# Will this change to a Trainium2 kernel pass its check?

The kernel runs 3 model parts in a row (bertb, ebf, cerebras) on the 8 cores of one Trainium2 chip. It is written with Tile and Bass and kept as a source tree under src/, which a build step joins into one file. The check builds it, runs it in the instruction-level simulator with the race detector on, and compares the outputs with a reference. The source before the change passes.

## The change

~~~diff
--- a/src/bertb/ffn.py
+++ b/src/bertb/ffn.py
@@ -1,5 +1,5 @@
 from src.bertb.config import LOC, WIDE
-from src.bertb.plan import ATT, B_DOWN, B_O
+from src.bertb.plan import ATT, B_DOWN, B_O, PE_VEC
 from src.common import stream
 from src.common.mm import accumulate, pair
 from src.common.types import ACT
@@ -11,10 +11,13 @@
         return [pair(k.arena, bank, 128)[:, b] for b in range(2)]
     return [k.arena.bank(bank, 64, 384, row0=64 * b) for b in range(2)]
 def pads(k, n):
-    k.nc.gpsimd.memset(k.t["rows1"][:], 0.0).then_inc(k.s.pool, 1)
+    k.nc.gpsimd.wait_ge(k.s.pe, PE_VEC)
     for name in ("recv", "x1T", "hidT"):
         k.nc.gpsimd.memset(k.t[name][:, :, LOC:], 0.0).then_inc(k.s.pool, 1)
-    return n._replace(pool=n.pool + 4)
+    return n._replace(pool=n.pool + 3)
+def zero_rows(k, n):
+    k.nc.gpsimd.memset(k.t["rows1"][:], 0.0).then_inc(k.s.pool, 1)
+    return n._replace(pool=n.pool + 1)
 def residual(k):
     nc, s, t = k.nc, k.s, k.t
     nc.tensor.wait_ge(s.first["own"], 64)
@@ -26,12 +29,12 @@
             part = slice(384 * b, 384 * b + 384)
             accumulate(nc, ps, [(t["ident"][0:rows, 0:m], t["own"][0:rows, i, part])], stop=False)
             accumulate(nc, ps, [(t["ones"][:, 0:m], t["rows0"][:, B_O + 384 * b : B_O + 384 * b + 384])], start=False, stop=False)
-def project(k, n):
+def project(k, n, pool):
     nc, s, t = k.nc, k.s, k.t
     wo = [k.u[f"bertb_wo{h}"] for h in range(2)]
     for w in wo:
         stream.arrived(nc.tensor, s, w)
-    nc.tensor.wait_ge(s.pool, n.pool)
+    nc.tensor.wait_ge(s.pool, pool)
     for i in ORDER:
         nc.tensor.wait_ge(s.rx["mix0b" if i == 0 else "mix0a"], 16)
         for r in range(8):
--- a/src/common/consts.py
+++ b/src/common/consts.py
@@ -18,7 +18,7 @@
         ],
     )
 def load_id(nc, s, t):
-    nc.gpsimd.dma_start(out=t["pid"][:], in_=bass.AP(nc.partition_id_tensor, 0, [[0, 128], [1, 1]])).then_inc(s.first["pid"], 16)
+    nc.sync.dma_start(out=t["pid"][:], in_=bass.AP(nc.partition_id_tensor, 0, [[0, 128], [1, 1]])).then_inc(s.first["pid"], 16)
 def emit(nc, s, n, t):
     nc.vector.memset(t["rows0"][:], 0.0).then_inc(s.dve, 1)
     nc.vector.memset(t["vec_rows"][:], 0.0).then_inc(s.dve, 1)
--- a/src/schedule.py
+++ b/src/schedule.py
@@ -40,9 +40,9 @@
             cerebras(k, n, pid)
         store(tc, outs, dram, t)
 def first_loads(k):
+    consts.load_id(k.nc, k.s, k.t)
     load.first_sync(k)
     load.first_act(k)
-    consts.load_id(k.nc, k.s, k.t)
 def bertb(k, pid):
     nc, s, t = k.nc, k.s, k.t
     n = consts.emit(nc, s, Counts(), t)
@@ -56,14 +56,16 @@
     n = project.frames(k, n)
     n = project.emit(k, n)
     n = attend.emit(k, n)
+    n = ffn.pads(k, n)
     n = attend.send_segs(k, n)
     n = attend.send_rest(k, n)
-    n = ffn.pads(k, n)
+    padded = n.pool
+    n = ffn.zero_rows(k, n)
     load.late_sync(k)
     ebf_load.rows(k, n.pool)
     ffn.residual(k)
     n = vec.transpose(nc, s, n, k.arena, t["vec_rows"], t["ident"], t["vec"], 4)
-    n = ffn.project(k, n)
+    n = ffn.project(k, n, padded)
     stream.load(nc, s, [u for u in k.u.values() if bertb_plan.PE_OUT < u.after <= ebf_plan.PE_ATTEND])
     n = norms.norm_a(k, n)
     n = taps.gate(k, n)
~~~

## Review

The diff moves the pid load to nc.sync, moves ffn.pads before attend.send_segs behind a wait on s.pe for PE_VEC, and splits off zero_rows. This read asks in what order src/schedule.py issues the stages around those calls.

~~~text
$ cat -n src/schedule.py | sed -n '1,80p'
1	from contextlib import ExitStack
2	from src.bertb import attend, ffn, load, norms, output, project
3	from src.bertb import plan as bertb_plan
4	from src.cerebras import attend as cer_attend
5	from src.cerebras import fold
6	from src.cerebras import load as cer_load
7	from src.cerebras import mlp as cer_mlp
8	from src.cerebras import out as cer_out
9	from src.cerebras import output as cer_output
10	from src.cerebras import plan as cer_plan
11	from src.cerebras import project as cer_project
12	from src.common import arena as A
13	from src.common import consts, exchange, sems, stream, vec
14	from src.common.kernel import Kernel
15	from src.common.types import BF16, Counts
16	from src.ebf import attend as ebf_attend
17	from src.ebf import gate, hand, merge, mlp, norm_in, taps
18	from src.ebf import load as ebf_load
19	from src.ebf import output as ebf_output
20	from src.ebf import plan as ebf_plan
21	from src.ebf import project as ebf_project
22	def run(tc, ins, outs):
23	    nc = tc.nc
24	    with ExitStack() as stack:
25	        arena = A.Arena(nc, stack)
26	        t = consts.tensors(arena) | bertb_plan.tensors(arena) | ebf_plan.tensors(arena) | cer_plan.tensors(arena)
27	        shapes = {"y0": [1280, 768], "y1": [768, 768], "y1_all": [256, 768], "xpad": [264, 768], "pbpad": [12, ebf_plan.PB]}
28	        dram = {name: nc.dram_tensor(f"{name}_rows", shape, BF16) for name, shape in shapes.items()}
29	        k = Kernel(nc, sems.alloc(tc), t, {}, arena, ins, dram)
30	        done = {(k.s.done, 1): [dram["y0"][:]], (k.s.done, 2): [dram["y1"][:]], (k.s.done, 3): [t["y2_all0"][:]]}
31	        rest = done[k.s.done, 4] = [x[:] for name, x in t.items() if name != "y2_all0"] + [arena.psum[:]]
32	        rest += [dram[x][:] for x in ("y1_all", "xpad", "pbpad")]
33	        with tc.tile_critical(name="stack", done=done):
34	            first_loads(k)
35	            pid = nc.sync.partition_id()
36	            k.u.update(stream.place(arena, bertb_plan.units(ins) + ebf_plan.units(ins, dram["pbpad"], pid) + cer_plan.units(ins, pid)))
37	            rest += [u.tensor[:] for u in k.u.values()]
38	            n = bertb(k, pid)
39	            n = ebf(k, n, pid)
40	            cerebras(k, n, pid)
41	        store(tc, outs, dram, t)
42	def first_loads(k):
43	    load.first_sync(k)
44	    load.first_act(k)
45	    consts.load_id(k.nc, k.s, k.t)
46	def bertb(k, pid):
47	    nc, s, t = k.nc, k.s, k.t
48	    n = consts.emit(nc, s, Counts(), t)
49	    load.first_pool(k)
50	    load.rows_sync(k)
51	    load.own_sync(k, pid)
52	    vec.load(nc, s, k.ins, t["vec_rows"])
53	    cer_load.columns(k, pid)
54	    ebf_load.position_bias(k)
55	    stream.load(nc, s, [u for u in k.u.values() if u.after <= bertb_plan.PE_OUT])
56	    n = project.frames(k, n)
57	    n = project.emit(k, n)
58	    n = attend.emit(k, n)
59	    n = attend.send_segs(k, n)
60	    n = attend.send_rest(k, n)
61	    n = ffn.pads(k, n)
62	    load.late_sync(k)
63	    ebf_load.rows(k, n.pool)
64	    ffn.residual(k)
65	    n = vec.transpose(nc, s, n, k.arena, t["vec_rows"], t["ident"], t["vec"], 4)
66	    n = ffn.project(k, n)
67	    stream.load(nc, s, [u for u in k.u.values() if bertb_plan.PE_OUT < u.after <= ebf_plan.PE_ATTEND])
68	    n = norms.norm_a(k, n)
69	    n = taps.gate(k, n)
70	    n = taps.merge(k, n)
71	    before_up = n
72	    ffn.up(k, n)
73	    n = ffn.down(k, before_up)
74	    n = norms.norm_m1(k, n, bertb_plan.PE_DOWN + 1)
75	    return taps.select(k, n)
76	def ebf(k, n, pid):
77	    n = norm_in.emit(k, n)
78	    n = ebf_project.keys(k, n)
79	    n = ebf_project.values(k, n)
80	    ebf_project.send(k, n)
~~~

src/schedule.py lines 42 to 75 showed first_loads, then consts.emit, loads, project, attend.emit, send_segs, send_rest, pads, residual, transpose and project. This read asks what the constants PE_VEC and the other PE marks are in the bertb plan, and which tiles recv, x1T and hidT share memory with.

~~~text
$ cat -n src/bertb/plan.py | sed -n '1,80p'
1	from concourse import bass
2	from src.bertb.config import D, HALF, LOC, T, WIDE
3	from src.common import arena as A
4	from src.common.stream import Unit, by_chunks
5	from src.common.types import BF16, F32
6	PAD = T + 8
7	def tensors(arena):
8	    first = [
9	        ("xs", [128, 10, D], BF16, 0),
10	        ("xT", [128, 6, PAD], BF16, 15360),
11	        ("wkqv", [128, 3, 6, 192], BF16, 30816),
12	        ("ka", [128, T], BF16, 42336),
13	        ("kb", [128, T], BF16, 44896),
14	        ("qa", [128, T], BF16, 47456),
15	        ("qbn", [64, PAD], BF16, 50016),
16	        ("qb", [128, 8 * HALF], BF16, 52608),
17	        ("vab", [128, 10, 2, 128], BF16, 54080),
18	        ("recv", [128, 8, WIDE], BF16, 59200),
19	        ("rows0", [128, 2112], BF16, 62272),
20	        ("own", [120, 2, D], BF16, 67136),
21	        ("gm_bm", [120, 2, D], BF16, 70208),
22	        ("pm", [128, 12], F32, 73280),
23	        ("nm", [128, 16], BF16, 73344),
24	        ("y0a", [128, 384], BF16, 73568),
25	        ("y0b", [120, D], BF16, 75104),
26	    ]
27	    over_xs = [
28	        ("pt", [128, 4, 512], BF16, 0),
29	        ("mixa", [64, PAD], BF16, 4096),
30	        ("send", [128, 8, LOC], BF16, 6688),
31	        ("rinv", [64, 512], F32, 9632),
32	        ("kept", [64, 2, 480], F32, 11680),
33	    ]
34	    ffn = [
35	        ("zhat0", [128, 384], BF16, 15392),
36	        ("zhat1", [120, D], BF16, 16896),
37	        ("x1T", [128, 6, WIDE], BF16, 18432),
38	        ("hidT", [128, 24, WIDE], BF16, 20736),
39	        ("tmp0", [128, 384], F32, 15392),
40	        ("gm_bm0", [128, 2, 384], BF16, 33024),
41	        ("tmp1", [120, D], F32, 29952),
42	    ]
43	    return A.table(arena, A.WORK, A.END, first + over_xs + ffn)
44	PE_PROJECT, PE_ATTEND, PE_VEC, PE_OUT, PE_NORM, PE_UP, PE_DOWN, PE_END = 0, 16, 19, 22, 24, 28, 52, 57
45	ATT = {"sc": 48, "mx": 48, "nm": 16, "rw": 16, "rc": 5, "st": 50, "ex": 50, "av": 50, "mv": 5}
46	B_KQV, B_O, B_DOWN = 0, 576, 1344
47	def units(ins):
48	    wo, up, down = ins["bertb_w_o"], ins["bertb_w_up"], ins["bertb_w_down"]
49	    lo, hi = slice(0, 64), slice(64, 128)
50	    out = []
51	    for h in range(2):
52	        a = bass.AP(wo, 128 * h * D, [[D, 64], [192 * D, 4], [1, D]])
53	        b = bass.AP(wo, 64 * D, [[D, 64], [192 * D, 4], [1, D]])
54	        out.append(Unit(f"bertb_wo{h}", [128, 4, D], [(lo, a), (hi, b)], PE_NORM))
55	    for b in range(4):
56	        src = up[:, 768 * b : 768 * b + 768].rearrange("(k p) n -> p k n", p=128)
57	        out.append(Unit(f"bertb_up{b}", [128, 6, 768], by_chunks(src, 3), PE_UP + 6 * b + 6))
58	    for b in range(4):
59	        src = down[768 * b : 768 * b + 768, :].rearrange("(k p) n -> p k n", p=128)
60	        out.append(Unit(f"bertb_down{b}", [128, 6, D], by_chunks(src, 3), PE_DOWN + b + 2))
61	    return out
~~~

This read asks what the first 80 lines of src/bertb/attend.py do on nc.gpsimd, and which counts of s.pool they increment or wait for.

~~~text
$ cat -n src/bertb/attend.py | sed -n '1,80p'
1	from src.bertb import project
2	from src.bertb.config import LOC, SEG0, T
3	from src.bertb.project import windows
4	from src.common import exchange
5	from src.common.mm import accumulate
6	from src.common.types import ACT, ALU, AX
7	CHUNKS = (("a", 1024, 256), ("a", 512, 512), ("b", 256, 480), ("a", 0, 512), ("b", 0, 256))
8	KEYS = ((0, 512), (512, 512), (1024, 256))
9	N_KEY = T // 128
10	N_UNIT = sum(-(-q // 128) for _, _, q in CHUNKS)
11	RING = 4
12	def units(c):
13	    _, q0, nq = CHUNKS[c]
14	    return [(q0 + u, min(128, nq - u)) for u in range(0, nq, 128)]
15	def unit0(c):
16	    return sum(len(units(i)) for i in range(c))
17	def mix_bank(c):
18	    return 7 - c % 2
19	def score(k, c, u, piece):
20	    nc, att = k.nc, k.s.att
21	    head, (q, m) = CHUNKS[c][0], units(c)[u]
22	    key, n = KEYS[piece]
23	    j = 3 * (unit0(c) + u) + piece
24	    ps = k.arena.bank(j % 3, m, n)
25	    pair = (k.t[f"q{head}"][:, q : q + m], k.t[f"k{head}"][:, key : key + n])
26	    accumulate(nc, ps, [pair], after=(att["mx"], j - 2) if j >= 3 else None).then_inc(att["sc"], 1)
27	    nc.vector.wait_ge(att["sc"], j + 1)
28	    nc.vector.tensor_reduce(k.t["pm"][0:m, j % 12 : j % 12 + 1], ps, AX.X, ALU.max).then_inc(att["mx"], 1)
29	def negate(k, c, u):
30	    nc, att = k.nc, k.s.att
31	    m, g = units(c)[u][1], unit0(c) + u
32	    nc.vector.wait_ge(att["mx"], 3 * g + 3)
33	    if g >= 8:
34	        nc.vector.wait_ge(att["rw"], g - 7)
35	    nc.vector.tensor_reduce(k.t["nm"][0:m, g % 8 : g % 8 + 1], k.t["pm"][0:m, 3 * g % 12 : 3 * g % 12 + 3], AX.X, ALU.max, negate=True).then_inc(att["nm"], 1)
36	def turn(k, c, u):
37	    nc, att = k.nc, k.s.att
38	    m, g = units(c)[u][1], unit0(c) + u
39	    nc.tensor.wait_ge(att["nm"], g + 1)
40	    if u == 0 and c >= 2:
41	        nc.tensor.wait_ge(att["mv"], c - 1)
42	    row = k.arena.bank(mix_bank(c), 1, m, 128 * u, row0=64)
43	    nc.tensor.matmul(row, k.t["nm"][0:m, g % 8 : g % 8 + 1], k.t["ident"][0:m, 0:m], start=True, stop=True).then_inc(att["rw"], 1)
44	def row_copy(k, c):
45	    head, q0, nq = CHUNKS[c]
46	    k.nc.scalar.wait_ge(k.s.att["rw"], unit0(c + 1))
47	    k.nc.scalar.copy(k.t[f"q{head}"][64:65, q0 : q0 + nq], k.arena.bank(mix_bank(c), 1, nq, row0=64)).then_inc(k.s.att["rc"], 1)
48	def turned(k, e):
49	    nc, att = k.nc, k.s.att
50	    c, i = e // N_KEY, e % N_KEY
51	    head, q0, nq = CHUNKS[c]
52	    if i == 0:
53	        nc.tensor.wait_ge(att["rc"], c + 1)
54	    keys, queries = k.t[f"k{head}"][:, 128 * i : 128 * i + 128], k.t[f"q{head}"][:, q0 : q0 + nq]
55	    accumulate(nc, k.arena.bank(3 + e % 3, 128, nq), [(keys, queries)], after=(att["ex"], e - 2) if e >= 3 else None).then_inc(att["st"], 1)
56	def exponential(k, c, i):
57	    nc, att = k.nc, k.s.att
58	    nq, e = CHUNKS[c][2], N_KEY * c + i
59	    nc.scalar.wait_ge(att["st"], e + 1)
60	    if e >= RING:
61	        nc.scalar.wait_ge(att["av"], e - RING + 1)
62	    nc.scalar.activation(out=k.t["pt"][:, e % RING, 0:nq], in_=k.arena.bank(3 + e % 3, 128, nq), func=ACT.Exp).then_inc(att["ex"], 1)
63	def product(k, c, i):
64	    nc, att = k.nc, k.s.att
65	    head, _, nq = CHUNKS[c]
66	    e = N_KEY * c + i
67	    values, exps = k.t["vab"][:, i, "ab".index(head), :], k.t["pt"][:, e % RING, 0:nq]
68	    accumulate(
69	        nc, k.arena.bank(mix_bank(c), 128, nq), [(values, exps)], start=i == 0, stop=i == N_KEY - 1, after=(att["ex"], e + 1)
70	    ).then_inc(att["av"], 1)
71	def log_sum(k, n, c):
72	    nc, s, att, t = k.nc, k.s, k.s.att, k.t
73	    nq = CHUNKS[c][2]
74	    nc.scalar.wait_ge(att["av"], N_KEY * (c + 1))
75	    if c:
76	        nc.scalar.wait_ge(att["mv"], c)
77	    nc.scalar.activation(out=t["rinv"][:, 0:nq], in_=k.arena.bank(mix_bank(c), 64, nq, row0=64), func=ACT.Ln).then_inc(s.act, 1)
78	def inverse(k, n, c):
79	    rinv = k.t["rinv"][:, 0 : CHUNKS[c][2]]
80	    k.nc.scalar.wait_ge(k.s.act, n.act + 2 * c + 1)
~~~

The diff changes src/common/consts.py at load_id from nc.gpsimd to nc.sync. This read asks who waits on s.first["pid"], who reads the pid tile, and how consts.emit counts s.pool and s.dve.

~~~text
$ cat -n src/common/consts.py | sed -n '1,70p'
1	from concourse import bass
2	from src.common import arena as A
3	from src.common.types import ALU, BF16, F32, U32
4	def tensors(arena):
5	    return A.table(
6	        arena, A.CONST, A.DIAG,
7	        [
8	            ("ident", [128, 128], BF16, 0),
9	            ("flip", [128, 128], BF16, 256),
10	            ("ones", [128, 512], BF16, 512),
11	            ("vec", [128, 384], F32, 1536),
12	            ("vec_rows", [128, 3, 128], BF16, 3072),
13	            ("par", [128, 8], F32, 3840),
14	            ("pid", [128, 1], U32, 3872),
15	            ("pid_f", [128, 1], F32, 3904),
16	            ("bit", [128, 1], U32, 3936),
17	            ("stat", [128, 32], F32, 3968),
18	        ],
19	    )
20	def load_id(nc, s, t):
21	    nc.gpsimd.dma_start(out=t["pid"][:], in_=bass.AP(nc.partition_id_tensor, 0, [[0, 128], [1, 1]])).then_inc(s.first["pid"], 16)
22	def emit(nc, s, n, t):
23	    nc.vector.memset(t["rows0"][:], 0.0).then_inc(s.dve, 1)
24	    nc.vector.memset(t["vec_rows"][:], 0.0).then_inc(s.dve, 1)
25	    nc.vector.memset(t["ones"][:], 1.0).then_inc(s.dve, 1)
26	    nc.vector.memset(t["par"][:, 4:5], -0.5).then_inc(s.dve, 1)
27	    nc.gpsimd.memset(t["ident"][:], 0.0).then_inc(s.pool, 1)
28	    nc.gpsimd.memset(t["flip"][:], 0.0).then_inc(s.pool, 1)
29	    nc.gpsimd.wait_ge(s.pool, n.pool + 2)
30	    for name, base, step, width in (("ident", 0, -1, 128), ("flip", -119, 1, 128)):
31	        nc.gpsimd.affine_select(
32	            out=t[name][:], in_=t[name][:], compare_op=ALU.not_equal, fill=1.0, base=base, pattern=[[step, width]], channel_multiplier=1
33	        ).then_inc(s.pool, 1)
34	    par, pid_f = t["par"], t["pid_f"]
35	    nc.vector.wait_ge(s.first["pid"], 16)
36	    nc.vector.tensor_copy(pid_f[:], t["pid"][:]).then_inc(s.dve, 1)
37	    nc.vector.tensor_scalar(t["bit"][:], t["pid"][:], 1, None, ALU.bitwise_and).then_inc(s.dve, 1)
38	    nc.vector.wait_ge(s.dve, n.dve + 6)
39	    nc.vector.tensor_scalar(par[:, 2:3], pid_f[:], 0.5, None, ALU.is_gt).then_inc(s.dve, 1)
40	    nc.vector.tensor_scalar(par[:, 3:4], pid_f[:], 6.5, None, ALU.is_lt).then_inc(s.dve, 1)
41	    nc.vector.tensor_copy(par[:, 0:1], t["bit"][:]).then_inc(s.dve, 1)
42	    nc.vector.wait_ge(s.dve, n.dve + 9)
43	    nc.vector.tensor_scalar(par[:, 1:2], par[:, 0:1], -1.0, 1.0, ALU.mult, ALU.add).then_inc(s.dve, 1)
44	    return n._replace(pool=n.pool + 4, dve=n.dve + 10)
~~~

PE_VEC is 19 and PE_ATTEND 16; x1T at 18432 and hidT at 20736 lie inside xT, which starts at 15360; load_id feeds pid to nc.vector. This read asks how attend.emit orders s.pool and s.pe.

~~~text
$ cat -n src/bertb/attend.py | sed -n '78,157p'
78	def inverse(k, n, c):
79	    rinv = k.t["rinv"][:, 0 : CHUNKS[c][2]]
80	    k.nc.scalar.wait_ge(k.s.act, n.act + 2 * c + 1)
81	    k.nc.scalar.activation(out=rinv, in_=rinv, func=ACT.Exp, scale=-1.0).then_inc(k.s.act, 1)
82	def mix(k, n, c):
83	    nc, s, att, t = k.nc, k.s, k.s.att, k.t
84	    head, q0, nq = CHUNKS[c]
85	    num, rinv = k.arena.bank(mix_bank(c), 64, nq), t["rinv"][:, 0:nq]
86	    nc.vector.wait_ge(s.act, n.act + 2 * c + 2)
87	    if head == "a":
88	        if q0 == 0:
89	            nc.vector.wait_ge(s.pool, n.pool + 1)
90	        nc.vector.tensor_tensor(t["mixa"][:, q0 : q0 + nq], num, rinv, ALU.mult).then_inc(att["mv"], 1)
91	        return
92	    dve = n.dve + 2 * (c // 2 - 1)
93	    for half in range(2):
94	        nc.vector.tensor_scalar(t["kept"][:, half, 0:nq], rinv, t["par"][0:64, 1 - half : 2 - half], None, ALU.mult).then_inc(s.dve, 1)
95	    for half in range(2):
96	        nc.vector.wait_ge(s.dve, dve + 1 + half)
97	        out = t["send"][64:128]
98	        if q0 == 0:
99	            out, by = out[:, :, 32 * half : 32 * half + 32], lambda ap: ap.rearrange("p (r q) -> p r q", r=8)
100	        else:
101	            out = out[:, :, 64:].rearrange("p r (g q) -> p g r q", g=3)[:, :, :, 20 * half : 20 * half + 20]
102	            by = lambda ap: ap.rearrange("p (g r q) -> p g r q", g=3, r=8)
103	        op = nc.vector.tensor_tensor(out, by(num), by(t["kept"][:, half, 0:nq]), ALU.mult)
104	    op.then_inc(att["mv"], 1)
105	PIECES = [(c, u, piece) for c in range(len(CHUNKS)) for u in range(len(units(c))) for piece in range(3)]
106	EARLY = 12
107	def step(j):
108	    return (j - EARLY) * 25 // 30 if j < 42 else 26 + (j - 42) * 3 // 2
109	def ahead(c, i):
110	    out = [(score, *PIECES[j]) for j in range(EARLY, len(PIECES)) if step(j) == N_KEY * c + i]
111	    if i in (5, 6) and c + 1 < len(CHUNKS):
112	        u = len(units(c + 1))
113	        out += [(turn, c + 1, j) for j in range(u) if (j == u - 1) == (i == 6)]
114	    return out
115	def run(k, item):
116	    item[0](k, *item[1:])
117	    if item[0] is score and item[3] == 2:
118	        negate(k, *item[1:3])
119	def emit(k, n):
120	    nc, s = k.nc, k.s
121	    nc.tensor.wait_ge(s.act, n.act)
122	    nc.tensor.wait_ge(s.dve, n.dve)
123	    nc.tensor.wait_ge(s.pool, 12)
124	    nc.scalar.preload_act_table_set("natural_log_exp_and_others")
125	    nc.scalar.wait_ge(s.pe, n.pe)
126	    nc.vector.wait_ge(s.pe, n.pe)
127	    for edge in (slice(SEG0 - 4, SEG0), slice(T, T + 8)):
128	        nc.vector.memset(k.t["mixa"][:, edge], 0.0)
129	    for c in range(3):
130	        for piece in PIECES[4 * c : 4 * c + 4]:
131	            run(k, (score, *piece))
132	        project.values(k, n, c)
133	    turn(k, 0, 0)
134	    turn(k, 0, 1)
135	    row_copy(k, 0)
136	    n = project.half_of_b(k, n)
137	    nc.tensor.wait_ge(s.act, n.act + 3)
138	    n = n._replace(pe=n.pe + 3, act=n.act + 3)
139	    for e in range(3):
140	        turned(k, e)
141	    for c in range(len(CHUNKS)):
142	        for i in range(N_KEY):
143	            exponential(k, c, i)
144	            if i == 1 and c:
145	                log_sum(k, n, c - 1)
146	            if i == 3 and c:
147	                inverse(k, n, c - 1)
148	                mix(k, n, c - 1)
149	            for item in ahead(c, i):
150	                if item == (score, 2, 0, 0):
151	                    nc.tensor.wait_ge(s.dve, n.dve)
152	                run(k, item)
153	            if i == 6 and c + 1 < len(CHUNKS):
154	                row_copy(k, c + 1)
155	            product(k, c, i)
156	            if N_KEY * c + i + 3 < N_KEY * len(CHUNKS):
157	                turned(k, N_KEY * c + i + 3)
~~~

The attend source to line 157 showed mix waiting on s.pool for n.pool plus 1 at line 89 and emit adding 3 to n.pe at line 138. This read asks what the end of emit, send_segs and send_rest wait for and increment.

~~~text
$ cat -n src/bertb/attend.py | sed -n '156,215p'
156	            if N_KEY * c + i + 3 < N_KEY * len(CHUNKS):
157	                turned(k, N_KEY * c + i + 3)
158	    log_sum(k, n, c)
159	    inverse(k, n, c)
160	    mix(k, n, c)
161	    return n._replace(act=n.act + 2 * len(CHUNKS), dve=n.dve + 4)
162	def send_segs(k, n):
163	    nc, s, t = k.nc, k.s, k.t
164	    nc.gpsimd.wait_ge(s.att["mv"], 2)
165	    nc.gpsimd.wait_ge(s.pool, n.pool)
166	    segs = windows(t["mixa"], SEG0 - 4, 40).rearrange("p (g r) q -> p g r q", g=3)
167	    nc.gpsimd.tensor_copy(t["send"][0:64, :, 64:].rearrange("p r (g q) -> p g r q", g=3), segs).then_inc(s.pool, 1)
168	    nc.gpsimd.wait_ge(s.att["mv"], 3)
169	    nc.gpsimd.wait_ge(s.pool, n.pool + 1)
170	    scatter(k, slice(64, LOC), "mix0a")
171	    return n._replace(pool=n.pool + 1)
172	def send_rest(k, n):
173	    nc, s, t = k.nc, k.s, k.t
174	    nc.gpsimd.wait_ge(s.att["mv"], 4)
175	    nc.gpsimd.tensor_copy(t["send"][0:64, :, 0:64], t["mixa"][:, 0:SEG0].rearrange("p (r q) -> p r q", r=8)).then_inc(s.pool, 1)
176	    nc.gpsimd.wait_ge(s.att["mv"], 5)
177	    nc.gpsimd.wait_ge(s.pool, n.pool + 1)
178	    scatter(k, slice(0, 64), "mix0b")
179	    return n._replace(pool=n.pool + 1)
180	def scatter(k, cols, sem):
181	    exchange.scatter(k, k.t["recv"][:, :, cols], k.t["send"][:, :, cols], sem, "R p S f -> S p R f")
~~~

This read asks which matmuls in src/bertb/project.py up to line 80 read xT, how many of the s.pe increments up to count 19 come there, and which gpsimd work those lines hold.

~~~text
$ cat -n src/bertb/project.py | sed -n '1,80p'
1	from concourse import bass
2	from src.bertb.config import HEAD, SEG0, T
3	from src.bertb.plan import B_KQV
4	from src.common.mm import accumulate
5	from src.common.types import ACT, ALU
6	CHUNKS = ((0, 512), (512, 512), (1024, 256))
7	SELECT = 8
8	def frames(k, n):
9	    nc, s, t = k.nc, k.s, k.t
10	    nc.gpsimd.wait_ge(s.pool, n.pool)
11	    for name in ("qa", "ka", "kb", "qb"):
12	        nc.gpsimd.memset(t[name][64:128, :], 0.0).then_inc(s.pool, 1)
13	    nc.gpsimd.wait_ge(s.pool, n.pool + 4)
14	    for head in range(2):
15	        nc.gpsimd.memset(t["vab"][:, :, head, HEAD:], 1.0).then_inc(s.pool, 1)
16	    nc.gpsimd.wait_ge(s.pool, n.pool + 6)
17	    for name in ("ka", "kb"):
18	        nc.gpsimd.memset(t[name][64:65, :], 1.0).then_inc(s.pool, 1)
19	    return n._replace(pool=n.pool + 8)
20	def select(k, n):
21	    nc, s, par = k.nc, k.s, k.t["par"]
22	    rows = k.t["rows0"][0:1, B_KQV : B_KQV + 576].rearrange("p (i c) -> p i c", i=3)
23	    nc.vector.wait_ge(s.first["row"], 48)
24	    nc.vector.wait_ge(s.dve, n.dve)
25	    for i, (w, p) in enumerate([(rows, 1)] + [(k.t["wkqv"][:, i], 128) for i in range(3)]):
26	        if i:
27	            nc.vector.wait_ge(s.first["w" + "kqv"[i - 1]], 16)
28	        nc.vector.tensor_scalar(w[:, :, 0:64], w[:, :, 0:64], par[0:p, 1:2], None, ALU.mult).then_inc(s.dve, 1)
29	        nc.vector.wait_ge(s.dve, n.dve + 2 * i + 1)
30	        nc.vector.scalar_tensor_tensor(w[:, :, 0:64], w[:, :, 128:192], par[0:p, 0:1], w[:, :, 0:64], ALU.mult, ALU.add).then_inc(s.dve, 1)
31	def transposes(k, n, lo, hi):
32	    nc, s, t = k.nc, k.s, k.t
33	    for i in range(lo, hi):
34	        bank = i % 4
35	        nc.tensor.wait_ge(s.first[f"x{i // 2}"], 16)
36	        if i >= 4:
37	            nc.tensor.wait_ge(s.act if i % 2 else s.dve, (n.act if i % 2 else n.dve) + evacs(i - 4))
38	        for c in range(6):
39	            op = nc.tensor.transpose(k.arena.bank16(bank, 128, 128, 128 * c), t["xs"][:, i, 128 * c : 128 * c + 128], t["ident"][:])
40	        op.then_inc(s.pe, 1)
41	        src = k.arena.bank16(bank, 128, 768).rearrange("p (c q) -> p c q", c=6)
42	        dst = t["xT"][:, :, 128 * i : 128 * i + 128]
43	        pe = n.pe + i + 2 * (i // 4) + 1
44	        if i % 2:
45	            nc.scalar.wait_ge(s.pe, pe)
46	            nc.scalar.copy(dst, src).then_inc(s.act, 1)
47	        else:
48	            nc.vector.wait_ge(s.pe, pe)
49	            nc.vector.tensor_copy(dst, src).then_inc(s.dve, 1)
50	def evacs(i):
51	    return i // 2 + 1 + 2 * (i // 4) + (SELECT if i % 2 == 0 and i >= 4 else 0)
52	def chunk(k, n, c):
53	    nc, s, t = k.nc, k.s, k.t
54	    lo, size = CHUNKS[c]
55	    done = min(4 * c + 4, 10)
56	    for j in range(2):
57	        g = 2 * c + j
58	        if c == 0:
59	            nc.tensor.wait_ge(s.dve, n.dve + 2 + 4 + 2 * j)
60	        if j == 0:
61	            nc.tensor.wait_ge(s.act, n.act + done // 2 + g)
62	            nc.tensor.wait_ge(s.dve, n.dve + done // 2 + g + (SELECT if c else 0))
63	        ps = k.arena.bank(4 + g % 4, 128, size)
64	        accumulate(nc, ps, [(t["wkqv"][:, j, i, 0:128], t["xT"][:, i, lo : lo + size]) for i in range(6)], stop=False)
65	        bias = t["rows0"][:, B_KQV + 192 * j : B_KQV + 192 * j + 128]
66	        accumulate(nc, ps, [(bias, t["ones"][:, 0:size])], start=False).then_inc(s.pe, 1)
67	        nc.vector.wait_ge(s.pe, n.pe + done + g + 1)
68	        nc.scalar.wait_ge(s.pe, n.pe + done + g + 1)
69	        a, b = (t["ka"], t["kb"]) if j == 0 else (t["qa"], t["qbn"])
70	        scale = 0.125 if j else 1.0
71	        nc.vector.tensor_scalar(a[0:64, lo : lo + size], ps[0:64], scale, None, ALU.mult).then_inc(s.dve, 1)
72	        nc.scalar.activation(out=b[0:64, lo : lo + size], in_=ps[64:128], func=ACT.Copy, scale=scale).then_inc(s.act, 1)
73	def emit(k, n):
74	    k.nc.tensor.wait_ge(k.s.pool, 4)
75	    for c in range(3):
76	        transposes(k, n, 4 * c, min(4 * c + 4, 10))
77	        if c == 0:
78	            select(k, n._replace(dve=n.dve + 2))
79	        chunk(k, n, c)
80	    return n._replace(pe=n.pe + 16, act=n.act + 11, dve=n.dve + 11 + SELECT)
~~~

attend line 89 awaits pool 13 counted from the n before pads: consts gives 4 and frames 8. The hazards include that wait with pads' increments, mixa reuse, xT reuse, pool 17 for project, pid on sync, and zero_rows. The attend source showed send_segs reading mixa through windows from SEG0 minus 4. This grep asks what values SEG0, T, LOC and WIDE have, and which lines define windows, so that the mixa columns can be computed.

~~~text
$ grep -rnE 'SEG0|^T |^T,|LOC.*=|WIDE.*=|def windows|HALF.*=' src/bertb
src/bertb/config.py:1:T = 1280
src/bertb/config.py:10:SEG0 = 512
src/bertb/config.py:11:LOC = 64 + SEGS * WIN
src/bertb/config.py:13:WIDE = 64 + 128
src/bertb/config.py:14:HALF = LOC // 2
src/bertb/project.py:2:from src.bertb.config import HEAD, SEG0, T
src/bertb/project.py:101:    tokens = k.t["qbn"][:, 0:SEG0].rearrange("p (r q) -> p r q", r=8)
src/bertb/project.py:104:        (out[:, 256:].rearrange("p (w q) -> p w q", w=24), lambda half: windows(k.t["qbn"], SEG0 - 4 + 20 * half, 20)),
src/bertb/project.py:112:def windows(tensor, first, width):
src/bertb/ffn.py:51:        ps, free = k.arena.bank(h % 4, 128, LOC), (s.act, n.act + h - 3) if h >= 4 else None
src/bertb/ffn.py:53:        accumulate(nc, ps, [(weights(c), t["x1T"][:, c, 0:LOC]) for c in range(6)], after=free).then_inc(s.pe, 1)
src/bertb/ffn.py:56:        nc.scalar.activation(out=t["hidT"][:, h, 0:LOC], in_=ps, func=ACT.Gelu_apprx_tanh, bias=bias).then_inc(s.act, 1)
src/bertb/attend.py:2:from src.bertb.config import LOC, SEG0, T
src/bertb/attend.py:127:    for edge in (slice(SEG0 - 4, SEG0), slice(T, T + 8)):
src/bertb/attend.py:166:    segs = windows(t["mixa"], SEG0 - 4, 40).rearrange("p (g r) q -> p g r q", g=3)
src/bertb/attend.py:175:    nc.gpsimd.tensor_copy(t["send"][0:64, :, 0:64], t["mixa"][:, 0:SEG0].rearrange("p (r q) -> p r q", r=8)).then_inc(s.pool, 1)
src/bertb/load.py:2:from src.bertb.config import D, SEG0, SEGS, WIN
src/bertb/load.py:34:    last = SEG0 + 256 * (SEGS - 1) - 4
src/bertb/load.py:39:        nc.sync.dma_start(out=own[WIN * g : WIN * g + WIN, 1, :], in_=x[bass.ds(pid * 32 + (SEG0 + 256 * g - 4), WIN), :]).then_inc(s.first["own"], 16)
~~~

The project source to line 80 gave frames' eight increments and emit's 16 of s.pe. This read asks how values and half_of_b read xT, which increments they give, and what windows returns.

~~~text
$ cat -n src/bertb/project.py | sed -n '81,125p'
81	def values(k, n, c):
82	    nc, s, t = k.nc, k.s, k.t
83	    lo, size = CHUNKS[c]
84	    tiles = size // 128
85	    if c == 2:
86	        nc.tensor.wait_ge(s.act, n.act + 1)
87	    for i in range(tiles):
88	        ps = k.arena.bank(4 + c % 2, 128, 128, 128 * i)
89	        accumulate(nc, ps, [(t["xT"][:, j, lo + 128 * i : lo + 128 * i + 128], t["wkqv"][:, 2, j, 0:128]) for j in range(6)], stop=False)
90	        op = accumulate(nc, ps, [(t["ones"][:, 0:128], t["rows0"][:, B_KQV + 384 : B_KQV + 512])], start=False)
91	    op.then_inc(s.pe, 1)
92	    nc.scalar.wait_ge(s.pe, n.pe + c + 1)
93	    v = k.arena.bank(4 + c % 2, 128, size).rearrange("p (i h c) -> p i h c", i=tiles, h=2)
94	    nc.scalar.copy(t["vab"][:, 4 * c : 4 * c + tiles, :, 0:HEAD], v).then_inc(s.act, 1)
95	def half_of_b(k, n):
96	    nc, s, par = k.nc, k.s, k.t["par"]
97	    nc.vector.memset(k.t["qbn"][:, T:], 0.0).then_inc(s.dve, 1)
98	    nc.vector.wait_ge(s.act, n.act)
99	    nc.vector.wait_ge(s.dve, n.dve + 1)
100	    out = k.t["qb"][0:64, :]
101	    tokens = k.t["qbn"][:, 0:SEG0].rearrange("p (r q) -> p r q", r=8)
102	    parts = (
103	        (out[:, 0:256].rearrange("p (r q) -> p r q", r=8), lambda half: tokens[:, :, 32 * half : 32 * half + 32]),
104	        (out[:, 256:].rearrange("p (w q) -> p w q", w=24), lambda half: windows(k.t["qbn"], SEG0 - 4 + 20 * half, 20)),
105	    )
106	    for dst, src in parts:
107	        nc.vector.tensor_scalar(dst, src(0), par[0:64, 1:2], None, ALU.mult).then_inc(s.dve, 1)
108	    for i, (dst, src) in enumerate(parts):
109	        nc.vector.wait_ge(s.dve, n.dve + 2 + i)
110	        nc.vector.scalar_tensor_tensor(dst, src(1), par[0:64, 0:1], dst, ALU.mult, ALU.add).then_inc(s.dve, 1)
111	    return n._replace(dve=n.dve + 5)
112	def windows(tensor, first, width):
113	    rows, cols = tensor.shape
114	    return bass.AP(tensor, first, [[cols, rows], [32, 24], [1, width]])
~~~

windows starts at column 508 and is 40 wide, chunk 3 writes 0 to 511, so columns 508 to 511 meet. Still open is pid's move to sync ahead of first_sync. This read asks what first_sync, first_act and first_pool put on each queue.

~~~text
$ cat -n src/bertb/load.py | sed -n '1,60p'
1	from concourse import bass
2	from src.bertb.config import D, SEG0, SEGS, WIN
3	from src.bertb.plan import B_DOWN, B_O, PE_OUT
4	def first_act(k):
5	    for i, name in enumerate("kqv"):
6	        w = k.ins[f"bertb_w_{name}"][:, :].rearrange("(k p) n -> p k n", p=128)
7	        k.nc.scalar.dma_start(out=k.t["wkqv"][:, i], in_=w).then_inc(k.s.first[f"w{name}"], 16)
8	def first_pool(k):
9	    k.nc.gpsimd.wait_ge(k.s.dve, 1)
10	    for i, name in enumerate("kqv"):
11	        b = bass.AP(k.ins[f"bertb_b_{name}"], 0, [[192, 1], [1, 192]])
12	        k.nc.gpsimd.dma_start(out=k.t["rows0"][0:1, 192 * i : 192 * i + 192], in_=b).then_inc(k.s.first["row"], 16)
13	def first_sync(k):
14	    nc, s = k.nc, k.s
15	    tiles = k.ins["bertb_x"][:, :].rearrange("(t p) d -> p t d", p=128)
16	    for i in range(5):
17	        nc.sync.dma_start(out=k.t["xs"][:, 2 * i : 2 * i + 2, :], in_=tiles[:, 2 * i : 2 * i + 2, :]).then_inc(s.first[f"x{i}"], 16)
18	def rows_sync(k):
19	    nc, s = k.nc, k.s
20	    nc.sync.wait_ge(s.dve, 1)
21	    for col, name in ((B_O, "bertb_b_o"), (B_DOWN, "bertb_b_down")):
22	        nc.sync.dma_start(out=k.t["rows0"][0:1, col : col + D], in_=bass.AP(k.ins[name], 0, [[D, 1], [1, D]])).then_inc(s.first["rows0"], 16)
23	    for i, name in enumerate(("bertb_g_m", "bertb_b_m")):
24	        nc.sync.dma_start(out=k.t["gm_bm"][:, i, :], in_=bass.AP(k.ins[name], 0, [[0, 120], [1, D]])).then_inc(s.first["bcast"], 16)
25	def late_sync(k):
26	    nc, s = k.nc, k.s
27	    nc.sync.wait_ge(s.pe, PE_OUT)
28	    for i, name in enumerate(("bertb_g_m", "bertb_b_m")):
29	        for b in range(2):
30	            src = bass.AP(k.ins[name], 384 * b, [[0, 64], [1, 384]])
31	            nc.sync.dma_start(out=k.t["gm_bm0"][64 * b : 64 * b + 64, i, :], in_=src).then_inc(s.first["bcast0"], 16)
32	def own_sync(k, pid):
33	    nc, s, x, own, pad = k.nc, k.s, k.ins["bertb_x"], k.t["own"], k.dram["xpad"]
34	    last = SEG0 + 256 * (SEGS - 1) - 4
35	    nc.sync.dma_start(out=pad[0:260, :], in_=x[last : last + 260, :]).then_inc(s.first["xpad"], 16)
36	    nc.sync.dma_start(out=pad[260:264, :], in_=x[0:4, :]).then_inc(s.first["xpad"], 16)
37	    nc.sync.dma_start(out=own[0:64, 0, :], in_=x[bass.ds(pid * 64, 64), :]).then_inc(s.first["own"], 16)
38	    for g in range(2):
39	        nc.sync.dma_start(out=own[WIN * g : WIN * g + WIN, 1, :], in_=x[bass.ds(pid * 32 + (SEG0 + 256 * g - 4), WIN), :]).then_inc(s.first["own"], 16)
40	    nc.sync.wait_ge(s.first["xpad"], 32)
41	    nc.sync.dma_start(out=own[2 * WIN : 3 * WIN, 1, :], in_=pad[bass.ds(pid * 32, WIN), :]).then_inc(s.first["own"], 16)
~~~

first_sync puts five x loads on sync and first_act three w loads on scalar; pid would go ahead of them and waits for nothing. Line 20 of src/bertb/load.py awaits dve 1, met by the first of four unwaited vector memsets. This read of the ebf load file asks whether the rows1 loads on sync still start after the zero_rows increment, which keeps the last count of the stage.

~~~text
$ cat -n src/ebf/load.py | sed -n '1,30p'
1	from concourse import bass
2	from src.ebf.plan import B_DOWN, B_MERGE, B_V, PB
3	def position_bias(k):
4	    nc, s, pad, pb = k.nc, k.s, k.dram["pbpad"], k.ins["ebf_pos_bias"]
5	    for lo, hi, src in ((4, 1539, 0), (0, 4, 0), (1539, PB, 0)):
6	        nc.sync.dma_start(out=pad[:, lo:hi], in_=pb[:, src : src + hi - lo]).then_inc(s.first["pbpad"], 16)
7	    nc.sync.wait_ge(s.first["pbpad"], 48)
8	def rows(k, pool):
9	    nc, s = k.nc, k.s
10	    nc.sync.wait_ge(s.pool, pool)
11	    for col, name in ((B_V, "ebf_b_v"), (B_MERGE, "ebf_b_merge"), (B_DOWN, "ebf_b_mdown")):
12	        nc.sync.dma_start(out=k.t["rows1"][0:1, col : col + 768], in_=bass.AP(k.ins[name], 0, [[768, 1], [1, 768]])).then_inc(s.first["row1"], 16)
~~~

The rows source answered that rows1 loads start at the passed count, which ends at zero_rows. Open for the run: is the mixa pair reported as a race, and of which kind?

## Verdict

1. The change puts three gpsimd memsets, each adding 1 to s.pool, before attend.send_segs; rows1 stays after send_rest, and pid goes to sync.
2. Counts before: consts.py 4 plus project.frames 8 gives 12. attend.py line 89 makes mix of chunk 3 wait for n.pool + 1 = 13, which was the send_segs copy (line 167). That wait ordered the copy's read of mixa before mix's write.
3. The copy reads windows from SEG0 - 4 = 508, width 40; chunk 3 writes columns 0 to 511. Columns 508 to 511 are shared.
4. attend.emit is called before pads, so line 89 still says 13. Count 13 is now a pads memset; the copy raises s.pool to 16. The copy's read and the vector write have no order.
5. Closed: x1T and hidT overwrite xT, but PE_VEC 19 is 16 plus three values increments (project.py line 91), the last xT matmuls there. project waits for 17, which gpsimd awaits at attend.py line 177 before zero_rows. ebf_load.rows waits for 18. pid on sync precedes loads that wait for nothing; vector waits on its own semaphore.
6. The PE does not wait for pads before count 19, so no cycle was seen.
7. Open: the detector could call the wait at 13 a semaphore race; one engine's increments are likely taken in order, as dve 1 in load.py line 20 suggests. The mixa overlap weighs most: data race.

Forecast: data race.

## The check

~~~text
tile_stack_bertb_ebf_cerebras.py: 43 modules, 2059 lines
E   concourse.bass_interp.WorkerRaceCondition: Worker process crashed during simulation: 1 (exit code 1), 2 (exit code 1), 3 (exit code 1), 4 (exit code 1), 5 (exit code 1), 6 (exit code 1), 7 (exit code 1), 8 (exit code 1)
E   Worker 1 raised bass_rust.RaceCondition: Single-core race (core 0)
E   WRITE(timed_kernel/mixa_122) without proper synchronization with prior op READ(timed_kernel/mixa_122) which is Pool instruction #24, but this WRITE is only synchronized with Pool instructions through #21.
E   Prior Instruction I-1167 :  PL TensorCopy wait:S[pool]>=15 out=[dt.bfloat16@timed_kernel/send_123_set+64:[[1472, 64], [40, 3], [184, 8], [1, 40]]] in=[dt.bfloat16@timed_kernel/mixa_122_set+508:[[1288, 64], [32, 24], [1, 40]]]  update:S[pool]++1 layer=timed_kernel
E   Current Instruction I-1119 : DVE TensorTensor wait:S[pool]>=13 out=[dt.bfloat16@timed_kernel/mixa_122_set:[[1288, 64], [1, 512]]] in=[dt.float32@psum_set+3072:[[4096, 64], [1, 512]], dt.float32@timed_kernel/rinv_124_set:[[512, 64], [1, 512]]] op=AluOpType.mult  update:S[att_mv]++1 layer=timed_kernel
E   Prior READ AP: PhysicalAccessPattern(ap=[[1288, 64], [32, 24], [1, 40]], offset=508, dtype=dt.bfloat16, dynamic_ap_info=None, memref='timed_kernel/mixa_122', memsetref='timed_kernel/mixa_122_set', shape_register=None, bass_ap=None)
E   Current WRITE AP: PhysicalAccessPattern(ap=[[1288, 64], [1, 512]], offset=0, dtype=dt.bfloat16, dynamic_ap_info=None, memref='timed_kernel/mixa_122', memsetref='timed_kernel/mixa_122_set', shape_register=None, bass_ap=None)
E   Shadow view of prior READ:488
E   Shadow view of current WRITE:524
E   Prior Instruction Traceback:
E     File "test_sim_stack_bertb_ebf_cerebras.py", line 1161, in test_tile_stack_bertb_ebf_cerebras
E       _rtest()
E     File "test_sim_stack_bertb_ebf_cerebras.py", line 867, in test_tile_stack_bertb_ebf_cerebras
E       _ret = tile_stack_bertb_ebf_cerebras_kernel(tc, ins, outs)
E     File "src/main.py:15, in tile_stack_bertb_ebf_cerebras_kernel
E       schedule__run(tc, ins, outs)
E     File "src/schedule.py:38, in schedule__run
E       n = schedule__bertb(k, pid)
E     File "src/schedule.py:60, in schedule__bertb
E       n = bertb_attend__send_segs(k, n)
E     File "src/bertb/attend.py:167, in bertb_attend__send_segs
E       nc.gpsimd.tensor_copy(t["send"][0:64, :, 64:].rearrange("p r (g q) -> p g r q", g=3), segs).then_inc(s.pool, 1)
E   Current Instruction Traceback:
E     File "test_sim_stack_bertb_ebf_cerebras.py", line 1161, in test_tile_stack_bertb_ebf_cerebras
E       _rtest()
E     File "test_sim_stack_bertb_ebf_cerebras.py", line 867, in test_tile_stack_bertb_ebf_cerebras
E       _ret = tile_stack_bertb_ebf_cerebras_kernel(tc, ins, outs)
E     File "src/main.py:15, in tile_stack_bertb_ebf_cerebras_kernel
E       schedule__run(tc, ins, outs)
E     File "src/schedule.py:38, in schedule__run
E       n = schedule__bertb(k, pid)
E     File "src/schedule.py:58, in schedule__bertb
E       n = bertb_attend__emit(k, n)
E     File "src/bertb/attend.py:148, in bertb_attend__emit
E       bertb_attend__mix(k, n, c - 1)
E     File "src/bertb/attend.py:90, in bertb_attend__mix
E       nc.vector.tensor_tensor(t["mixa"][:, q0 : q0 + nq], num, rinv, common_types__ALU.mult).then_inc(att["mv"], 1)
E   caused by RuntimeError: in instruction I-1119: OpDebugInfo(OpDebugInfoData { op_name: None, tensorizer_id: None, filename: Some("tile_stack_bertb_ebf_cerebras.py"), lineno: Some(466), bass_funcname: Some("bertb_attend__mix"), kernel_name: Some("test_tile_stack_bertb_ebf_cerebras:timed_kernel"), 
E   (The other workers' errors are in this exception's `raised`, and on stderr.)
1 failed
~~~

## Finding the cause

The result answered that the mixa pair is reported as RaceCondition: the write at attend.py line 90 waits for pool 13, the copy at line 167 waits for pool 15. The patch moves line 89 to the copy's new count. Does the race detector then accept the mixa pair, and does the check pass?

The RaceCondition names the DVE write of mixa columns 0 to 511 (src/bertb/attend.py line 90, wait pool>=13) and the Pool read of mixa from column 508 (line 167, wait pool>=15), which share columns 508 to 511. Line 89 waits for n.pool + 1 with n as it was before ffn.pads: 4 from consts.emit plus 8 from project.frames is 12. Before the change the thirteenth increment was the copy. The added call of ffn.pads ahead of attend.send_segs in src/schedule.py puts three memset increments, 13 to 15, before it, and the copy now raises s.pool to 16. The write is therefore synchronized with Pool instructions only through #21, while the copy is #24. Line 89 must wait for 12 + 3 + 1 = 16.

~~~diff
--- a/src/bertb/attend.py
+++ b/src/bertb/attend.py
@@ -86,7 +86,7 @@
     nc.vector.wait_ge(s.act, n.act + 2 * c + 2)
     if head == "a":
         if q0 == 0:
-            nc.vector.wait_ge(s.pool, n.pool + 1)
+            nc.vector.wait_ge(s.pool, n.pool + 4)
         nc.vector.tensor_tensor(t["mixa"][:, q0 : q0 + nq], num, rinv, ALU.mult).then_inc(att["mv"], 1)
         return
     dve = n.dve + 2 * (c // 2 - 1)
~~~

The check likely passes. The vector write of mixa then waits for pool 16, the count of the copy. The copy itself waits for att mv 2 and pool 15, both reached before chunk 3 is mixed, so no cycle is expected.

~~~text
tile_stack_bertb_ebf_cerebras.py: 43 modules, 2059 lines
Relative error of output 0 in the simulator: 3.541e-03
Relative error of output 1 in the simulator: 5.658e-03
Relative error of output 2 in the simulator: 6.468e-03
1 passed
~~~

## Why

In src/bertb/attend.py, line 89 makes the vector write of mixa columns 0 to 511 wait for s.pool at n.pool + 1, which is 13. Before the change, count 13 was the send_segs copy at line 167, which reads mixa from column 508. The change calls ffn.pads between attend.emit and send_segs, so three memsets take counts 13 to 15 and the copy raises s.pool to 16. The first run reported a RaceCondition on mixa: the write was synchronized with Pool instructions through #21, the copy was #24. With n.pool + 4 as the only further edit, the check passed. In the source before the change and in the version that passed, the count awaited at line 89 was the copy's; in the run that failed, an earlier memset brought it.

Read before the verdict: src/schedule.py:1-80, src/bertb/plan.py:1-80, src/bertb/attend.py:1-80, src/common/consts.py:1-70, src/bertb/attend.py:78-157, src/bertb/attend.py:156-215, src/bertb/project.py:1-80, src/bertb/project.py:81-125, src/bertb/load.py:1-60, src/ebf/load.py:1-30.
